# Will this change to a Trainium2 kernel pass its check?

The kernel runs 3 model parts in a row (bertl, olmo1, exaone) on the 8 cores of one Trainium2 chip. It is written with Tile and Bass and kept as a source tree under src/, which a build step joins into one file. The check builds it, runs it in the instruction-level simulator with the race detector on, and compares the outputs with a reference. The source before the change passes.

## The change

~~~diff
--- a/src/schedule.py
+++ b/src/schedule.py
@@ -28,6 +28,7 @@
 from src.olmo1.config import SLICES
 STAGES = ["start", "q0", "q1", "a1", "u0", "d0", "u1", "d1", "qa", "qb", "ab", "ga", "da", "gb0", "gb1", "gb2", "gb3", "db", "tail"]
 RINGS = {"mm": [0, 1, 2], "up": [0, 1, 2, 5], "ln": [3, 5], "pv": [5], "sc": [3, 4], "tp": [6, 7], "l3": [5, 6, 7], "sums": [3, 4, 6, 7]}
+WARM = "warm"
 SEMS = 18
 IN_ORDER = {ENG.PE, ENG.Activation, ENG.DVE, ENG.Pool, ENG.SP}
 def plan():
@@ -56,7 +57,12 @@
     yield from e_load.down_weights(cx)
 def run_order(cx, stages):
     for s in stages:
-        lead(cx.loads, s) if isinstance(s, int) else lead(s, 1)
+        if s is WARM:
+            warm(cx, 2)
+        elif isinstance(s, int):
+            lead(cx.loads, s)
+        else:
+            lead(s, 1)
 def first_layer(cx):
     scalar, vector = cx.nc.scalar.copy, cx.nc.vector.tensor_copy
     act.want(cx, act.EXP)
@@ -93,7 +99,9 @@
     norm0, project1, norm1 = b_oproj.finish(cx, 0), b_oproj.project(cx, 1), b_oproj.finish(cx, 1)
     lead(norm0, 1)
     cx.enter("u0")
-    drain(project1, norm0)
+    drain(project1)
+    warm(cx, 4, "sc")
+    drain(norm0)
     lead(norm1, 1)
     cx.stream.hold(cx.live["b_x1", 0])
     o_load.qkv_weights(cx, "lo")
@@ -105,7 +113,7 @@
     fold = o_load.fold_qkv_weights(cx)
     scalar(cx.new("o_vec")[:], cx.t["o_vec16"][:])
     drain(b_oproj.residual(cx, 0))
-    warm(cx, 4, "sc")
+    warm(cx, 6, "sc")
     up0 = b_ffn.up(cx, 0)
     drain(up0)
     cx.enter("d0")
@@ -146,11 +154,11 @@
     qkv1, norm0 = o_entry.qkv(cx, 1), o_norm.run(cx, 0)
     a123, g0 = o_attention.run(cx, (1, 2, 3)), o_ffn.gate(cx, 0, ["ab", "ga", "ga", "ga"])
     run_order(cx, [qkv1, 1, qkv1, qkv1, 1, qkv1, qkv1, 1, qkv1, qkv1, a123, 1])
-    run_order(cx, [qkv1, norm0, a123, norm0, qkv1, 1, a123, qkv1, qkv1, 1])
+    run_order(cx, [qkv1, norm0, a123, norm0, qkv1, 1, WARM, a123, WARM, qkv1, qkv1, 1])
     drain(norm0, qkv1)
     lead(cx.loads, 2)
     cx.enter("ab")
-    run_order(cx, [a123, a123, 1, a123, 1, a123, 1, g0, a123, a123, g0, a123])
+    run_order(cx, [WARM, a123, WARM, a123, 1, WARM, a123, 1, a123, 1, g0, a123, a123, g0, a123])
     drain(a123)
     run_order(cx, [g0, g0])
     cx.enter("ga")
~~~

## Review

The diff adds one warm call and enlarges another in first_layer, and adds a WARM step to run_order. This grep asks where warm is defined and which other callers and banks it has across src/.

~~~text
$ grep -rnE '\bwarm\b|def lead|def drain|"warm|RINGS|SEMS' src
src/schedule.py:12:from src.common.matmul import warm
src/schedule.py:30:RINGS = {"mm": [0, 1, 2], "up": [0, 1, 2, 5], "ln": [3, 5], "pv": [5], "sc": [3, 4], "tp": [6, 7], "l3": [5, 6, 7], "sums": [3, 4, 6, 7]}
src/schedule.py:31:SEMS = 18
src/schedule.py:37:        cx = Ctx(tc, ins, outs, stack, plan(), STAGES, RINGS)
src/schedule.py:41:        stack.enter_context(exchange.opened(cx, inbox.SIZES, drams, SEMS))
src/schedule.py:63:    warm(cx, 7)
src/schedule.py:101:    warm(cx, 6, "sc")
src/schedule.py:108:    warm(cx, 4, "sc")
src/schedule.py:142:        warm(cx, 2)
src/common/order.py:4:def drain(*stages):
src/common/order.py:12:def lead(stage, pieces):
src/common/consts.py:15:        bf("warm", (512,), first, last),
src/common/matmul.py:21:def warm(cx, n, role="mm"):
src/common/matmul.py:22:    if "warm" not in cx.t:
src/common/matmul.py:23:        cx.nc.vector.memset(cx.new("warm")[:], 0.0)
src/common/matmul.py:24:    zero, bank = cx.t["warm"], cx.bank(role, [P, 512])
~~~

The grep showed warm defined at src/common/matmul.py:21 with callers at src/schedule.py:63, 101, 108 and 142, and the warm tile spec at src/common/consts.py:15. This read asks what warm writes and how it takes its bank.

~~~text
$ cat -n src/common/matmul.py | sed -n '1,60p'
1	from src.common.dims import BF16, P
2	from src.common.order import arrived
3	def accumulate(cx, out, pairs, first=True, last=True, section=False):
4	    end = len(pairs) - 1
5	    for i, (lhsT, rhs) in enumerate(pairs):
6	        cx.last_pe = ins = cx.nc.tensor.matmul(out, lhsT, rhs, start=first and i == 0, stop=last and i == end)
7	        section or arrived(cx, ins)
8	    return ins
9	def side_by_side(cx, role, rows, chunks, banks=1):
10	    stride = 32 if rows <= 32 else 64
11	    outs = []
12	    while len(outs) < chunks:
13	        group = [cx.bank(role, [P, 512]) for _ in range(banks)]
14	        outs += [group[i % banks][at : at + rows, :] for i, at in enumerate(range(0, P, stride))]
15	    return outs[:chunks]
16	def accumulate_chunks(cx, outs, steps):
17	    for i, (lhsT, rhs) in enumerate(steps):
18	        for n, out in enumerate(outs):
19	            cx.last_pe = cx.nc.tensor.matmul(out, lhsT, rhs(n), start=i == 0, stop=i == len(steps) - 1)
20	            arrived(cx, cx.last_pe)
21	def warm(cx, n, role="mm"):
22	    if "warm" not in cx.t:
23	        cx.nc.vector.memset(cx.new("warm")[:], 0.0)
24	    zero, bank = cx.t["warm"], cx.bank(role, [P, 512])
25	    for i in range(n):
26	        cx.nc.tensor.matmul(bank[:], zero[:, :P], zero[:], start=i == 0, stop=i == n - 1)
27	def flip(cx, src, blocks, tokens, evacuate, group=8):
28	    per = min(blocks, 1024 // tokens, group)
29	    view = src.rearrange("t (p k) -> t k p", k=blocks)
30	    for k0 in range(0, blocks, per):
31	        n = min(per, blocks - k0)
32	        bank = cx.bank("tp", [P, per, tokens], dtype=BF16)
33	        for i in range(n):
34	            cx.nc.tensor.transpose(bank[:, i, :], view[:, k0 + i, :], cx.t["ident"][:tokens, :tokens])
35	        evacuate(bank[:, :n, :], k0, n)
~~~

The definition of warm was located at src/common/matmul.py:21, and the tile spec in src/common/consts.py takes first and last stages as its bounds. This read asks during which stages the warm tile is live, since the change now uses it in later stages.

~~~text
$ cat -n src/common/consts.py | sed -n '1,40p'
1	from concourse import bass
2	from src.common.arena import bf, f32
3	from src.common.dims import ALU, BF16, CORES, DIE, OWN, P
4	PAD = 2 * OWN
5	BIAS = 64
6	RESID = 3 * OWN
7	def plan(first, last):
8	    return [
9	        bf("ident", (P,), first, last),
10	        bf("fold", (2 * PAD + OWN,), first, last),
11	        bf("fold2", (RESID,), first, last),
12	        bf("resid", (RESID,), first, last),
13	        bf("mine", (P,), first, last, OWN),
14	        bf("ones", (P,), first, last),
15	        bf("warm", (512,), first, last),
16	        f32("power", (OWN,), first, last),
17	    ]
18	def diagonal(g, ap, width, base=0, fill=1.0, step=-1):
19	    g.affine_select(out=ap, in_=ap, compare_op=ALU.not_equal, fill=fill, base=base, pattern=[[step, width]], channel_multiplier=1)
20	def build(cx):
21	    nc, g = cx.nc, cx.nc.gpsimd
22	    ident, fold, fold2, resid, ones = (cx.new(n) for n in ("ident", "fold", "fold2", "resid", "ones"))
23	    g.memset(ident[:], 0.0)
24	    diagonal(g, ident[:], P)
25	    g.memset(fold[:], 0.0)
26	    for r in range(CORES):
27	        diagonal(g, fold[:, PAD : PAD + OWN], OWN, base=-OWN * r)
28	    g.memset(fold2[:], 0.0)
29	    for j in range(2):
30	        rows = slice(j * DIE * OWN, (j + 1) * DIE * OWN)
31	        g.tensor_copy(fold2[rows, j * OWN : (j + 1) * OWN], fold[rows, PAD : PAD + OWN])
32	    g.memset(resid[:], 0.0)
33	    diagonal(g, resid[:], RESID)
34	    g.memset(resid[BIAS : BIAS + 1, :], 1.0)
35	    nc.vector.memset(ones[:], 1.0)
36	    nc.vector.memset(cx.new("power")[:], -0.5)
37	def build_mine(cx):
38	    nc, mine = cx.nc, cx.new("mine")
39	    store = nc.dram_tensor("ident_store", [P, P], BF16)
40	    nc.gpsimd.dma_start(out=store[:, :], in_=cx.t["ident"][:])
~~~

The grep listed warm calls at src/schedule.py:63, 101, 108 and 142, without their stages. This read asks in which stage the calls at lines 63 and 101 stand and what surrounds them.

~~~text
$ cat -n src/schedule.py | sed -n '28,107p'
28	from src.olmo1.config import SLICES
29	STAGES = ["start", "q0", "q1", "a1", "u0", "d0", "u1", "d1", "qa", "qb", "ab", "ga", "da", "gb0", "gb1", "gb2", "gb3", "db", "tail"]
30	RINGS = {"mm": [0, 1, 2], "up": [0, 1, 2, 5], "ln": [3, 5], "pv": [5], "sc": [3, 4], "tp": [6, 7], "l3": [5, 6, 7], "sums": [3, 4, 6, 7]}
31	SEMS = 18
32	IN_ORDER = {ENG.PE, ENG.Activation, ENG.DVE, ENG.Pool, ENG.SP}
33	def plan():
34	    return inbox.plan("start", "tail") + consts.plan("start", "tail") + b_plan.buffers() + o_plan.buffers() + e_plan.buffers()
35	def run(tc, ins, outs):
36	    with ExitStack() as stack:
37	        cx = Ctx(tc, ins, outs, stack, plan(), STAGES, RINGS)
38	        cx.y0 = [tc.nc.dram_tensor(f"y0_{s}", [CORES, 48, 1024], BF16) for s in range(2)]
39	        cx.y1 = tc.nc.dram_tensor("y1_0", [CORES, 16, 2048], BF16)
40	        drams = [d[:, :, :] for d in [*cx.y0, cx.y1]]
41	        stack.enter_context(exchange.opened(cx, inbox.SIZES, drams, SEMS))
42	        stack.enter_context(tc.manual_schedule(engines=IN_ORDER))
43	        both_last(cx, second_layer(cx, first_layer(cx)))
44	def loads(cx):
45	    yield from o_load.tables(cx)
46	    yield from e_load.past(cx, "k")
47	    yield from o_load.o_weights(cx)
48	    for s in range(SLICES):
49	        yield from o_load.gate_weights(cx, s)
50	    yield from o_load.down_weights(cx)
51	    yield from e_load.qkv_weights(cx)
52	    yield from e_load.past(cx, "v")
53	    yield from e_load.o_weights(cx)
54	    for n in ("gate", "up"):
55	        yield from e_load.gate_weights(cx, n)
56	    yield from e_load.down_weights(cx)
57	def run_order(cx, stages):
58	    for s in stages:
59	        lead(cx.loads, s) if isinstance(s, int) else lead(s, 1)
60	def first_layer(cx):
61	    scalar, vector = cx.nc.scalar.copy, cx.nc.vector.tensor_copy
62	    act.want(cx, act.EXP)
63	    warm(cx, 7)
64	    consts.build(cx)
65	    cx.loads = loads(cx)
66	    b_load.first(cx)
67	    b_load.o_weights(cx)
68	    b_load.up_weights(cx)
69	    o_load.vectors(cx, cx.nc.sync)
70	    e_load.vectors(cx, cx.nc.sync)
71	    b_wdown = b_load.down_weights(cx)
72	    lead(b_wdown, 1)
73	    cx.core = cx.nc.gpsimd.partition_id()
74	    b_load.residuals(cx, 0)
75	    b_load.residuals(cx, 1)
76	    consts.build_mine(cx)
77	    o_load.constants(cx)
78	    cx.enter("q0")
79	    qkv0 = b_qkv.run(cx, 0)
80	    lead(qkv0, 3)
81	    b_load.vectors(cx, "qvec", vector)
82	    drain(qkv0)
83	    cx.enter("q1")
84	    mixes, qkv1 = b_attention.run(cx), b_qkv.run(cx, 1)
85	    for pieces in (2, 1, 1, 2, 1, 1):
86	        lead(mixes, 1)
87	        lead(qkv1, pieces)
88	    drain(qkv1, mixes)
89	    cx.stream.hold(cx.live["b_mix", 1])
90	    drain(b_wdown)
91	    b_load.vectors(cx, "fvec", scalar)
92	    drain(b_oproj.project(cx, 0))
93	    norm0, project1, norm1 = b_oproj.finish(cx, 0), b_oproj.project(cx, 1), b_oproj.finish(cx, 1)
94	    lead(norm0, 1)
95	    cx.enter("u0")
96	    drain(project1, norm0)
97	    lead(norm1, 1)
98	    cx.stream.hold(cx.live["b_x1", 0])
99	    o_load.qkv_weights(cx, "lo")
100	    o_load.qkv_weights(cx, "hi")
101	    warm(cx, 6, "sc")
102	    drain(norm1)
103	    e_load.tables(cx)
104	    e_load.constants(cx)
105	    fold = o_load.fold_qkv_weights(cx)
106	    scalar(cx.new("o_vec")[:], cx.t["o_vec16"][:])
107	    drain(b_oproj.residual(cx, 0))
~~~

The warm tile is planned from start to tail by src/schedule.py:34, its first use at line 63 stands before consts.build, and warm takes one bank per call from ring mm (0, 1, 2) or sc (3, 4). The hazards are a live mm bank in stages qb or ab taken by the rotation, a live sc bank in u0 or d0, a PE order cycle, and a shifted ring parity. The import in src/common/consts.py:2 names src/common/arena.py: how are slots and banks issued there?

~~~text
$ cat -n src/common/arena.py | sed -n '35,110p'
35	    placed, offsets = [], {}
36	    for b in order:
37	        lo, hi = at[b.first], at[b.last]
38	        assert lo <= hi, b.name
39	        pos = 0
40	        for start, end in sorted((s, e) for s, e, first, last in placed if first <= hi and lo <= last):
41	            if pos + b.nbytes <= start:
42	                break
43	            pos = max(pos, end)
44	        offsets[b.name] = pos
45	        placed.append((pos, pos + b.nbytes, lo, hi))
46	    return max(end for _, end, _, _ in placed), offsets
47	class Arena:
48	    def __init__(self, tc, stack, bufs, stages, rings):
49	        self.plan = {b.name: b for b in bufs}
50	        assert len(self.plan) == len(bufs), "two buffers of one name"
51	        used = pack(bufs, stages)
52	        assert used <= SBUF_BYTES, f"the plan needs {used} bytes a partition"
53	        self.sbuf = stack.enter_context(tc.sbuf_pool(name="arena", bufs=1))
54	        self.psum = stack.enter_context(tc.psum_pool(name="banks", bufs=1))
55	        self.rings, self.turn, self.count = rings, dict.fromkeys(rings, 0), 0
56	        self.stages, self.stage = stages, 0
57	    def enter(self, stage):
58	        assert self.stages.index(stage) >= self.stage, stage
59	        self.stage = self.stages.index(stage)
60	    def alive(self, name):
61	        b = self.plan[name]
62	        assert self.stages.index(b.first) <= self.stage <= self.stages.index(b.last), (name, self.stages[self.stage])
63	        return b
64	    def new(self, name):
65	        b = self.alive(name)
66	        return self.sbuf.tile([b.parts, *b.free], b.dtype, offset=b.offset, name=name)
67	    def slot(self, name):
68	        turn = self.turn.setdefault(name, 0)
69	        self.turn[name] += 1
70	        count = sum(n.rpartition(".")[0] == name for n in self.plan)
71	        return self.new(f"{name}.{turn % count}")
72	    def bank(self, role, shape, dtype=F32):
73	        ring = self.rings[role]
74	        at = ring[self.turn[role] % len(ring)]
75	        self.turn[role] += 1
76	        self.count += 1
77	        size = 4 if dtype == F32 else 2
78	        for d in shape[1:]:
79	            size *= d
80	        assert size <= BANK_BYTES, shape
81	        return self.psum.tile(shape, dtype, offset=at * BANK_BYTES, name=f"{role}{self.count}")
82	def ring(make, name, slots, *rest):
83	    return [make(f"{name}.{i}", *rest) for i in range(slots)]
84	def bf(name, free, first, last, parts=P):
85	    return Buf(name, free, BF16, first, last, parts)
86	def f32(name, free, first, last, parts=P):
87	    return Buf(name, free, F32, first, last, parts)
~~~

Lines 95 to 107 of src/schedule.py showed project1 and norm0 drained together, with norm1 led once before the second warm. This read asks how the second layer interleaves qkv1, norm0, a123 and g0 at the places where WARM is inserted.

~~~text
$ cat -n src/schedule.py | sed -n '107,175p'
107	    drain(b_oproj.residual(cx, 0))
108	    warm(cx, 4, "sc")
109	    up0 = b_ffn.up(cx, 0)
110	    drain(up0)
111	    cx.enter("d0")
112	    down0 = b_ffn.down(cx, 0, ("dve", "act"))
113	    cx.stream.hold(cx.live["b_x1", 1])
114	    lead(cx.loads, 6)
115	    drain(b_oproj.residual(cx, 1), down0, some(fold, 3))
116	    cx.enter("u1")
117	    up1 = b_ffn.up(cx, 1)
118	    run_order(cx, [up1, up1, fold, up1, fold, up1, fold])
119	    drain(up1)
120	    act.want(cx, act.EXP)
121	    return fold
122	def second_layer(cx, fold):
123	    f0, n0 = b_finish.run(cx, 0), o_entry.norm(cx, 0)
124	    cx.enter("d1")
125	    d1 = b_ffn.down(cx, 1, ("act", "act"))
126	    cx.stream.hold(cx.live["b_sums", 0])
127	    run_order(cx, [f0, 4, d1, f0, d1, d1, n0])
128	    keys = e_keys.turn(cx, "ddaaaaaa")
129	    drain(d1, n0, fold, o_load.turn_tables(cx))
130	    lead(keys, 2)
131	    cx.stream.hold(cx.live["o_n", 0])
132	    lead(cx.loads, 4)
133	    cx.enter("qa")
134	    qkv0 = o_entry.qkv(cx, 0)
135	    f1, n1 = b_finish.run(cx, 1), o_entry.norm(cx, 1)
136	    run_order(cx, [f1, f1, *[qkv0] * 3, keys, *[qkv0] * 3, keys, n1, *[qkv0] * 3, keys, *[qkv0] * 3, keys])
137	    drain(n1, qkv0, keys)
138	    cx.enter("qb")
139	    a0 = o_attention.run(cx, (0,))
140	    for _ in range(4):
141	        lead(a0, 1)
142	        warm(cx, 2)
143	    drain(a0)
144	    cx.stream.hold(cx.live["o_n", 1])
145	    lead(cx.loads, 2)
146	    qkv1, norm0 = o_entry.qkv(cx, 1), o_norm.run(cx, 0)
147	    a123, g0 = o_attention.run(cx, (1, 2, 3)), o_ffn.gate(cx, 0, ["ab", "ga", "ga", "ga"])
148	    run_order(cx, [qkv1, 1, qkv1, qkv1, 1, qkv1, qkv1, 1, qkv1, qkv1, a123, 1])
149	    run_order(cx, [qkv1, norm0, a123, norm0, qkv1, 1, a123, qkv1, qkv1, 1])
150	    drain(norm0, qkv1)
151	    lead(cx.loads, 2)
152	    cx.enter("ab")
153	    run_order(cx, [a123, a123, 1, a123, 1, a123, 1, g0, a123, a123, g0, a123])
154	    drain(a123)
155	    run_order(cx, [g0, g0])
156	    cx.enter("ga")
157	    n1 = o_norm.run(cx, 1)
158	    run_order(cx, [g0, 1, g0] * 4 + [n1, n1, g0, n1])
159	    drain(g0)
160	    return n1
161	def both_last(cx, n1):
162	    cx.enter("da")
163	    drain(n1, o_ffn.down(cx, 0))
164	    b_finish.output(cx)
165	    weave(second_group(cx), third_layer(cx))
166	    end = e_ffn.finish(cx)
167	    lead(end, 2)
168	    drain(o_finish.run(cx, 3))
169	    o_finish.send(cx, 2, 3)
170	    drain(end)
171	    for j in (2, 3):
172	        o_finish.store(cx, j)
173	def second_group(cx):
174	    slots = ["gb0", "gb1", "gb2", "gb3"]
175	    gate, y1 = o_ffn.gate(cx, 1, slots), o_finish.run(cx, 0)
~~~

The warm body at src/common/matmul.py:24 obtains its bank with cx.bank. This grep asks for the list of bank requests and of yields in src/olmo1.

~~~text
$ grep -rnE '\.bank\(|side_by_side\(|\byield\b' src/olmo1
src/olmo1/norm.py:15:        banks = side_by_side(cx, ("tp", "sums")[g], rows, per, banks=2)
src/olmo1/norm.py:20:        yield
src/olmo1/norm.py:27:    yield
src/olmo1/norm.py:39:    yield
src/olmo1/finish.py:15:    nc, bank = cx.nc, cx.bank(("mm", "sc")[j > 1], [P, 512])
src/olmo1/finish.py:28:    yield
src/olmo1/attention.py:10:        live[i, h] = scores = cx.bank("sc", [P, (i + 1) * P])
src/olmo1/attention.py:27:        bank = cx.bank("pv", [P, P])
src/olmo1/attention.py:38:    yield from pipeline(units, (0, score), (0, exp), (1, divide), (2, turn), (3, mixing), (4, output))
src/olmo1/attention.py:45:        cx.pipe.copy("project", ("act", "dve", "act", "act")[n], cx.bank("mm", [P, 512]), pairs, part[:], [mix, *weights], part)
src/olmo1/ffn.py:22:            bank, sums = cx.bank("mm", [P, at]), []
src/olmo1/ffn.py:28:            yield
src/olmo1/ffn.py:52:        cx.pipe.copy("down", ("dve", "act")[n % 2], cx.bank("mm", [P, 512]), pairs, part[:], used, part)
src/olmo1/ffn.py:65:        yield
src/olmo1/load.py:17:    yield
src/olmo1/load.py:21:        src, dst, bank = cx.t["o_turn16"], cx.new(f"o_{n}"), cx.bank("tp", [P, P, TILES])
src/olmo1/load.py:26:        yield
src/olmo1/load.py:44:        yield
src/olmo1/load.py:46:    yield from by_block(cx, "o_wo", "olmo1_w_o", range(HEADS))
src/olmo1/load.py:51:        yield from pieces(cx, f"o_w{n}.{s}", [src[:, k : k + KHALF] for k in (0, KHALF)])
src/olmo1/load.py:53:    yield from by_block(cx, "o_wdown", "olmo1_w_down", range(KF))
src/olmo1/load.py:56:    yield from pieces(cx, name, [src[k] for k in blocks])
src/olmo1/entry.py:15:    yield
src/olmo1/entry.py:22:    yield
src/olmo1/entry.py:35:        banks = [cx.bank("mm", [P, width]) for _ in "qkv"]
src/olmo1/entry.py:49:                yield
src/olmo1/entry.py:54:    yield
src/olmo1/entry.py:66:    swapped = cx.bank("sc", [P, width])
~~~

src/common/arena.py:72-81 shows bank choosing purely by turn, with no check that the bank is free, so a new tile can be given the bytes of one still in use. src/olmo1/entry.py:35 requests three mm banks, the whole ring, ahead of a yield at line 49. At what pieces of qkv1 do these banks stay open, and does WARM fall among them?

~~~text
$ cat -n src/olmo1/entry.py | sed -n '10,85p'
10	    for i in range(2):
11	        norm.feed(x[:, i * 512 : (i + 1) * 512])
12	    norm.close(EPS)
13	    n, nT = cx.new(f"o_n.{g}"), cx.new(f"o_nT.{g}")
14	    norm.norm(n[:], x[:])
15	    yield
16	    per, batches = KHALF // NORMED_PARTS[g], []
17	    def out(bank, k0, c):
18	        nc.vector.tensor_copy(nT[:, k0 : k0 + c, :], bank[:, :, ROWS - own(g) :])
19	        batches.append((normed_in(cx, g, k0 // per), nT[:, k0 : k0 + c, :]))
20	    flip(cx, n, KHALF, ROWS, out, group=per)
21	    cx.live["o_n", g] = cx.ex.spread(*batches) if g else cx.ex.gather(*batches[0], "R p k t -> S p R k t")
22	    yield
23	def by_sender(ap):
24	    return ap.rearrange("p (j r i) -> p r j i", r=CORES, i=OWN)
25	def gathered(ap):
26	    return ap.rearrange("p (r j i) -> p r j i", r=CORES, i=OWN)
27	def qkv(cx, g):
28	    nc, t, at = cx.nc, cx.t, span(g)
29	    if g == 0:
30	        for n in ("o_qT", "o_kT", "o_v"):
31	            cx.new(n)
32	    width = at.stop - at.start
33	    late = []
34	    for h in range(HEADS):
35	        banks = [cx.bank("mm", [P, width]) for _ in "qkv"]
36	        for half in range(2):
37	            for part, (n, scale) in enumerate((("o_qT", SCALE), ("o_kT", 1.0), ("o_v", 1.0))):
38	                cols = slice((part * HEADS + h) * E, (part * HEADS + h + 1) * E)
39	                blocks = range(half * KHALF // 2, (half + 1) * KHALF // 2)
40	                pairs = [(t["o_wqkv"][:, k, cols], normed_block(cx, g, k)) for k in blocks]
41	                if half:
42	                    raw = cx.arena.slot("o_raw")
43	                    evacuate = lambda bank: nc.scalar.mul(by_sender(raw[:, :width]), gathered(bank), scale)
44	                    operands = [t["o_wqkv"], t[NORMED[g]]]
45	                    cx.pipe.run("qkv", "act", banks[part], pairs, evacuate, operands, [raw], first=False)
46	                    late.append((n, raw[:, :width], h))
47	                else:
48	                    accumulate(cx, banks[part][:], pairs, last=False)
49	                yield
50	                if len(late) > (2, 1)[g] or late and not half:
51	                    place(cx, g, *late.pop(0))
52	    for one in late:
53	        place(cx, g, *one)
54	    yield
55	def place(cx, g, n, raw, h):
56	    t, at = cx.t, span(g)
57	    if n == "o_v":
58	        tiles = slice(GROUPS[g][0], GROUPS[g][-1] + 1)
59	        turn(cx, raw, t[n][:, tiles, h * E : (h + 1) * E], len(GROUPS[g]), cx.nc.scalar.copy)
60	    else:
61	        rotate(cx, raw, t[n][:, h, at], at)
62	def rotate(cx, raw, dst, at):
63	    v, t = cx.nc.vector, cx.t
64	    width = at.stop - at.start
65	    turned, scaled = (cx.arena.slot(n)[:, :width] for n in ("o_turn", "o_scaled"))
66	    swapped = cx.bank("sc", [P, width])
67	    cx.nc.tensor.matmul(swapped[:], t["o_swap"][:], raw, start=True, stop=True)
68	    v.tensor_tensor(scaled, raw, t["o_cos"][:, at], ALU.mult)
69	    v.tensor_tensor(turned, swapped[:], t["o_sin"][:, at], ALU.mult)
70	    v.tensor_tensor(dst, scaled, turned, ALU.add)
~~~

The stage lists at src/schedule.py:148-149 lead qkv1 one piece at a time, and lead counts pieces in src/common/order.py, found by the first grep. This read asks what one led piece is, and what arrived adds to the order.

~~~text
$ cat -n src/common/order.py | sed -n '1,60p'
1	SENDS = "sends"
2	def arrived(cx, ins):
3	    cx.tc.declare_no_dep(ins.ins, group=SENDS, reason="the arrivals count this core's own copy")
4	def drain(*stages):
5	    for s in stages:
6	        for _ in s:
7	            pass
8	def weave(*stages):
9	    left = list(stages)
10	    while left:
11	        left = [s for s in left if next(s, left) is not left]
12	def lead(stage, pieces):
13	    for _ in range(pieces):
14	        next(stage, None)
15	def some(stage, pieces):
16	    for _ in range(pieces):
17	        yield next(stage, None)
18	def pipeline(units, *phases):
19	    last = max(lag for lag, _ in phases)
20	    for step in range(len(units) + last):
21	        for lag, phase in phases:
22	            if 0 <= step - lag < len(units):
23	                phase(*units[step - lag])
24	        yield
~~~

Each head takes three mm banks at src/olmo1/entry.py:35 and yields six times at line 49. Before WARM, src/schedule.py:148-149 leads qkv1 seven plus two, nine pieces, six plus three: the second head's q, k and v banks have their first halves (last=False) and wait for the second. Lines so far do not show how Tile treats a tile placed over one used again later. Where does lib/concourse decide overlap, release and waiting?

~~~text
$ grep -rnE 'overlap|deadlock|def (release|tile|_release|alloc)|released|use.after|stale|manual_schedule' lib/concourse/tile.py
(library or docs, not printed)
~~~

The grep pointed in lib/concourse/tile.py to line 1581 for the tile method, line 93 for a deadlock text and line 2147 for overlaps, without yet the rule. This grep asks whether docs/ states what becomes of an older tile at the same offset that is still accessed after a new one is made.

~~~text
$ grep -rnE 'offset=|overlap|same (offset|bytes|place)|deadlock|older tile|after (its|the) (release|slot)|releas' docs
(library or docs, not printed)
~~~

The docs grep answered only in part: docs/trainium-docs/programming-models/02-tile.md line 29 says a tile may be put at a byte offset and names a section on tile offsets. This grep in that file asks what happens when a new tile covers an older one's bytes and the older one is accessed afterwards on the same in-order engine.

~~~text
$ grep -rnE 'offset|[Dd]eadlock|earlier tile|older|in.order|[Cc]ycle|same bytes' docs/trainium-docs/programming-models/02-tile.md
(library or docs, not printed)
~~~

The file 02-tile.md answered it: a tile's first write waits until tiles written earlier on its bytes had their last use, and in a manual_schedule region, where the listed engines keep the written order, the compile stops as a deadlock if an instruction waits for a slot and nothing but an instruction written behind it on the same engine would free that slot. Src lines 148-149 put WARM after nine qkv1 pieces, with three mm banks half accumulated. HEADS and cx.pipe.run were not read. Does the check stop with that cycle?

## Verdict

1. The change adds and resizes warm calls. Each takes one bank by turn (src/common/matmul.py:24). src/common/arena.py:72-81 does not test whether the bank is free.
2. The tile warm lives from start to tail (src/schedule.py:34, src/common/consts.py:15), so the later reads are covered.
3. src/olmo1/entry.py:35 takes three mm banks per head; ring mm is banks 0, 1, 2 (src/schedule.py:30). Six pieces follow: three first halves (line 48, last=False), then three second halves with first=False on the same banks (line 45).
4. src/schedule.py:148 leads seven qkv1 pieces and line 149 two before the first WARM: nine, six plus three. All three banks of the second head are then open. Before the change a piece of a123 stood between these and the second halves, and no warm.
5. The new WARM takes one of these banks, whichever the turn. Its first matmul on PE must wait for the older tile's last use. That use is a second-half accumulation, likely on PE, and its later evacuation. Both are issued after the warm. IN_ORDER (line 32) keeps PE in written order, so each waits for the other. This weighs most and fires: deadlock at the build.
6. Open: the sc warm after project1 in u0, sc banks held by norm0 or norm1, and the WARM steps in stage ab beside the attention project banks were not followed. HEADS, likely more than one, was not read either. They weigh less than step 5.

Forecast: deadlock.

## The check

~~~text
tile_stack_bertl_olmo1_exaone.py: 41 modules, 1833 lines
E   concourse.bass_interp.DeadlockException: Deadlock detected!
E   Tile mm119_9038 (needed by I-9039, InstMatmult from src/common/matmul.py:26) is waiting for a slot of tag 'offset=0 bytes=2048 bufs=1 align_bytes=32' of pool 'banks' (bufs=1); all of that tag's slots are held by mm111_8961.
E   If the tiles on a line above must be live at the same time, raise bufs= for their tag or give some of them another tag.
E   If tiles on the same bytes must be live at the same time, give one of them other bytes, for example with offset= or a larger ring window.
Core 0 deadlocked waiting for tile slot mm119_9038 (space=PSUM, bytes=262144, tag=Some("offset=0 bytes=2048 bufs=1 align_bytes=32_banks_98")) in I-9039
(cores stuck: [0]; every core's waits and its program are in check.log)
1 failed
~~~

## Finding the cause

The check stopped at the build with the cycle: the tile mm119_9038 of src/common/matmul.py:26 waits for offset 0, held by mm111_8961. A bank free at both WARM steps of stage qb is needed. This read asks when src/olmo1/attention.py takes its sc, pv and mm banks and when it last uses them.

~~~text
$ cat -n src/olmo1/attention.py | sed -n '1,50p'
1	from src.common import softmax
2	from src.common.dims import P
3	from src.common.matmul import accumulate
4	from src.common.order import pipeline
5	from src.olmo1.config import E, HEADS
6	from src.olmo1.plan import part_in
7	def run(cx, tiles):
8	    nc, t, live, sums = cx.nc, cx.t, {}, cx.ex.set()
9	    def score(i, h):
10	        live[i, h] = scores = cx.bank("sc", [P, (i + 1) * P])
11	        at = slice(i * P, (i + 1) * P)
12	        nc.tensor.matmul(scores[:], t["o_qT"][:, h, at], t["o_kT"][:, h, : at.stop], start=True, stop=False)
13	        nc.tensor.matmul(scores[:, at], t["ident"][:], t["o_mask"][:], start=False, stop=True)
14	    def exp(i, h):
15	        raw, col = cx.arena.slot("o_raw_p"), cx.arena.slot("o_col")
16	        softmax.exp(cx, live[i, h][:], raw[:, : (i + 1) * P], col)
17	        live[i, h] = raw, col
18	    def divide(i, h):
19	        prob, (raw, col) = cx.arena.slot("o_p"), live[i, h]
20	        softmax.divide(cx, prob[:, : (i + 1) * P], raw[:, : (i + 1) * P], col)
21	        live[i, h] = prob
22	    def turn(i, h):
23	        probT = cx.arena.slot("o_pT")
24	        softmax.turn(cx, live[i, h], probT[:, : i + 1, :], i + 1, (nc.vector.tensor_copy, nc.scalar.copy)[h])
25	        live[i, h] = probT
26	    def mixing(i, h):
27	        bank = cx.bank("pv", [P, P])
28	        accumulate(cx, bank[:], [(t["o_v"][:, k, h * E : (h + 1) * E], live[i, h][:, k, :]) for k in range(i + 1)])
29	        if h == 0:
30	            live[i] = cx.arena.slot("o_mix")
31	        nc.vector.tensor_copy(live[i][:, h, :], bank[:])
32	    def output(i, h):
33	        if h == HEADS - 1:
34	            project(cx, i, live[i], sums)
35	            if i == tiles[-1]:
36	                sums.close()
37	    units = [(i, h) for h in range(HEADS) for i in tiles]
38	    yield from pipeline(units, (0, score), (0, exp), (1, divide), (2, turn), (3, mixing), (4, output))
39	def project(cx, j, mix, sums):
40	    for n in range(4):
41	        part = cx.arena.slot("o_part")
42	        at = slice(n * 512, (n + 1) * 512)
43	        weights = [cx.t[f"o_wo.{h}"] for h in range(HEADS)]
44	        pairs = [(mix[:, h, :], w[:, at]) for h, w in enumerate(weights)]
45	        cx.pipe.copy("project", ("act", "dve", "act", "act")[n], cx.bank("mm", [P, 512]), pairs, part[:], [mix, *weights], part)
46	        sums.scatter(part_in(cx, j)[:, at], part[:], "R (S i) n -> S (R i) n")
~~~

The grep for bank requests listed side_by_side at src/olmo1/norm.py:15 with roles tp and sums, ahead of a yield at line 20. This read asks whether norm0 keeps those banks open over its yields, and which banks they are.

~~~text
$ cat -n src/olmo1/norm.py | sed -n '1,45p'
1	from src.common.consts import fold_window
2	from src.common.dims import ALU, OWN, P
3	from src.common.matmul import accumulate_chunks, flip, side_by_side
4	from src.common.norms import Layer, inverse_root, power
5	from src.olmo1.config import EPS, GROUPS, KD, own
6	from src.olmo1.plan import ROWS, TOGETHER, VEC, hidden_in, part_in, rows_out
7	def run(cx, g):
8	    nc, t, rows = cx.nc, cx.t, own(g)
9	    norm, x1 = Layer(cx, f"o_n2.{g}"), cx.new(f"o_x16.{g}")
10	    at = lambda n: slice(n * 512, (n + 1) * 512)
11	    steps = [(t["ident"][:ROWS, ROWS - rows : ROWS], lambda n: t[f"b_y0.{g}"][:, at(n % 2)])]
12	    steps += [(fold_window(cx, i, rows), lambda n, j=j: part_in(cx, j)[:, at(n)]) for i, j in enumerate(GROUPS[g])]
13	    per = 4 if rows <= 32 else 2
14	    for first in range(0, 4, per):
15	        banks = side_by_side(cx, ("tp", "sums")[g], rows, per, banks=2)
16	        accumulate_chunks(cx, banks, [(w, lambda n, x=x: x(first + n)) for w, x in steps])
17	        for n, bank in enumerate(banks):
18	            norm.feed(bank)
19	            nc.scalar.copy(x1[:, at(first + n)], bank)
20	        yield
21	    m, banks = cx.new(f"o_m.{g}"), []
22	    cx.new(f"o_hT.{g}")
23	    norm.close(EPS, (inverse_root, power)[g])
24	    norm.norm(m[:, : 3 * 512], x1[:, : 3 * 512])
25	    norm.shift()
26	    norm.norm_act(m[:, 3 * 512 :], x1[:, 3 * 512 :])
27	    yield
28	    flip(cx, m, KD, rows, lambda *bank: banks.append(bank))
29	    at, batches = 0, []
30	    for part, tiles in enumerate(TOGETHER[g]):
31	        tokens, hT = tiles * OWN, rows_out(cx, g, part)
32	        for bank, k0, c in banks:
33	            gain = t["o_vec"][:, VEC["g_m"] + k0 : VEC["g_m"] + k0 + c]
34	            scale = gain.unsqueeze(2).to_broadcast([P, c, tokens])
35	            nc.vector.tensor_tensor(hT[:, k0 : k0 + c, :], bank[:, :, at : at + tokens], scale, ALU.mult)
36	        batches.append((hidden_in(cx, g, part), hT))
37	        at += tokens
38	    cx.live["o_h", g] = cx.ex.spread(*batches, whole=True) if g else cx.ex.gather(*batches[0], "R p k t -> S p R k t")
39	    yield
~~~

Both src/olmo1/entry.py:45 and src/olmo1/attention.py:45 pass banks to cx.pipe, which has not been seen. This grep asks where the pipe is defined and which lines call its run, copy or flush.

~~~text
$ grep -rnE 'class .*Pipe|pipe\b.*=|def (run|copy|flush|step)\(|pipe\.(flush|close)|HEADS *=|HEADS,|^def turn' src
src/olmo1/norm.py:7:def run(cx, g):
src/olmo1/config.py:5:HEADS = 2
src/olmo1/plan.py:4:from src.olmo1.config import D, E, GROUPS, HALF, HEADS, KD, KF, KHALF, QKV, SLICES, T, TILES, own
src/olmo1/plan.py:16:        *ring(bf, "o_wo", HEADS, (D,), "a1", "ab"),
src/olmo1/plan.py:26:        bf("o_qT", (HEADS, T), "qa", "ab"),
src/olmo1/plan.py:27:        bf("o_kT", (HEADS, T), "qa", "ab"),
src/olmo1/plan.py:32:        *ring(bf, "o_mix", 4, (HEADS, P), "qb", "ab"),
src/olmo1/finish.py:14:def run(cx, j):
src/olmo1/attention.py:7:def run(cx, tiles):
src/olmo1/load.py:4:from src.olmo1.config import E, HALF, HEADS, KD, KF, KHALF, SLICES, TILES
src/olmo1/load.py:18:def turn_tables(cx):
src/olmo1/entry.py:5:from src.olmo1.config import E, EPS, GROUPS, HEADS, KHALF, SCALE, own, span
src/olmo1/entry.py:45:                    cx.pipe.run("qkv", "act", banks[part], pairs, evacuate, operands, [raw], first=False)
src/bertl/finish.py:8:def run(cx, s):
src/bertl/attention.py:7:def run(cx):
src/bertl/ffn.py:46:        cx.pipe.copy("down", engines[n], bank, pairs[early:], part[:, at], used, part, first=not early)
src/bertl/qkv.py:5:def run(cx, s):
src/schedule.py:36:def run(tc, ins, outs):
src/common/pipe.py:2:class Pipe:
src/common/pipe.py:6:    def run(self, name, engine, bank, pairs, evacuate, operands, results, **how):
src/common/pipe.py:18:    def copy(self, name, engine, bank, pairs, out, operands, result, **how):
src/common/context.py:18:        self.stream, self.pipe, self.last_pe = Stream(self), Pipe(self), None
src/common/softmax.py:10:def turn(cx, prob, dst, blocks, copy):
src/exaone/config.py:9:HEADS = G + 1
src/exaone/plan.py:3:from src.exaone.config import B, CHUNKS, D, E, G, HEADS, KD, KF, PAD, PIECES, QKV
src/exaone/plan.py:24:        *[f32(f"e_rope{n}", (HEADS, 2, E // 2), "u0", "gb3", B) for n in "ab"],
src/exaone/plan.py:35:        f32("e_sq", (HEADS, E), "gb1", "gb2", B),
src/exaone/plan.py:37:        f32("e_rot", (HEADS, E), "gb1", "gb2", B),
src/exaone/plan.py:38:        f32("e_qk", (HEADS, E), "gb1", "gb2", B),
src/exaone/attention.py:8:def run(cx):
src/exaone/qkv.py:4:from src.exaone.config import B, E, EPS, G, HEADS, KD, PAD, QKV
src/exaone/qkv.py:10:def run(cx):
src/exaone/qkv.py:33:    nc.vector.tensor_tensor(sq[:], heads, ms[:, 2].unsqueeze(2).to_broadcast([B, HEADS, E]), ALU.mult)
src/exaone/keys.py:3:def turn(cx, engines):
~~~

The message names mm111 as the holder and mm119 as the waiting tile, without the source line of the holder. This grep asks what else check.log says of these two tiles and of their instructions.

~~~text
$ grep -rnE 'mm111_8961|mm119_9038|I-9039|I-896[0-9]' check.log
2:Core 0, ins I-9040, InstMatmult from src/common/matmul.py:26 deadlocked waiting for instruction I-9039, InstMatmult from src/common/matmul.py:26 to start in instruction I-9040
307:Core 0, ins I-9173, InstMatmult from src/common/matmul.py:26 deadlocked waiting for instruction I-9039, InstMatmult from src/common/matmul.py:26 to start in instruction I-9173
309:Core 0, ins I-9174, InstMatmult from src/common/matmul.py:26 deadlocked waiting for instruction I-9039, InstMatmult from src/common/matmul.py:26 to start in instruction I-9174
55010:Core 0, ins I-19129, BassTilePoolBoundary (release boundary of pool banks) from src/schedule.py:37 deadlocked waiting for instruction I-9039, InstMatmult from src/common/matmul.py:26 to complete in instruction I-19129
63590:Core 0, ins I-19130, BassTilePoolBoundary (release boundary of pool arena) from src/schedule.py:37 deadlocked waiting for instruction I-9039, InstMatmult from src/common/matmul.py:26 to complete in instruction I-19130
69546:Core 0, ins I-20684, BassTileRelease from test_sim_stack_bertl_olmo1_exaone.py::865 deadlocked waiting for instruction I-9039, InstMatmult from src/common/matmul.py:26 to complete in instruction I-20684
76239:Core 0 deadlocked waiting for tile slot mm119_9038 (space=PSUM, bytes=262144, tag=Some("offset=0 bytes=2048 bufs=1 align_bytes=32_banks_98")) in instruction I-9039
86423:I-9062:  PE Matmult out=[sym_ap(mm111_8961)] in=[sym_ap(in_s0_101), sym_ap(o_wqkv_4123)] start_tensor_calc=False stop_tensor_calc=False tile_size=(128, 128) tile_position=(0, 0)  layer=timed_kernel
86424:I-9063:  PE Matmult no_sync_deps=[I-9062] out=[sym_ap(mm111_8961)] in=[sym_ap(in_s0_101), sym_ap(o_wqkv_4123)] start_tensor_calc=False stop_tensor_calc=False tile_size=(128, 128) tile_position=(0, 0)  layer=timed_kernel
86425:I-9064:  PE Matmult no_sync_deps=[I-9063] out=[sym_ap(mm111_8961)] in=[sym_ap(in_s0_101), sym_ap(o_wqkv_4123)] start_tensor_calc=False stop_tensor_calc=False tile_size=(128, 128) tile_position=(0, 0)  layer=timed_kernel
86426:I-9065:  PE Matmult no_sync_deps=[I-9064] out=[sym_ap(mm111_8961)] in=[sym_ap(in_s0_101), sym_ap(o_wqkv_4123)] start_tensor_calc=False stop_tensor_calc=True tile_size=(128, 128) tile_position=(0, 0)  update:S[pipe_pe_act]++1 layer=timed_kernel
86428:I-9067: ACT Activation no_sync_deps=[I-9066] out=[sym_ap(o_raw.3_9059)] in=[sym_ap(mm111_8961), 0, 0.088388348, 0] func=ActivationFunctionType.Identity  update:S[pipe_act]++1 layer=timed_kernel
86904:I-9866:  PL RemoteWaitInc deps=[I-6208,I-6183,I-7492,I-7341,I-8952,I-8373,I-6435,I-6460,I-7744,I-7719,I-5806,I-6838,I-6687,I-7996,I-8902,I-7971,I-2962,I-6939,I-6184,I-6033,I-7065,I-7342,I-8374,I-8223,I-6436,I-9079,I-8475,I-8903,I-7720,I-7569,I-8601,I-6663,I-6688,I-9029,I-7972,I-6940,I-6915,I-6034,I-7066,I-5883,I-
[cut]
~~~

Check.log shows I-9062 to I-9065 on PE writing mm111_8961 after I-9039, so the held tile is the half-accumulated one; HEADS is 2. The sc banks close within each piece in src/olmo1/attention.py:10-16 and entry.py:66-69. This read asks whether the pipe keeps any bank open after its call.

~~~text
$ cat -n src/common/pipe.py | sed -n '1,40p'
1	from src.common.matmul import accumulate
2	class Pipe:
3	    def __init__(self, cx):
4	        self.cx, alloc, nc = cx, cx.tc.alloc_semaphore, cx.nc
5	        self.engines = {e: (q, alloc(f"pipe_pe_{e}"), alloc(f"pipe_{e}")) for e, q in (("act", nc.scalar), ("dve", nc.vector))}
6	    def run(self, name, engine, bank, pairs, evacuate, operands, results, **how):
7	        self.sums(name, engine, bank, [(bank[:], pairs, how)], evacuate, operands, results)
8	    def sums(self, name, engine, bank, sums, evacuate, operands, results):
9	        queue, pe, copied = self.engines[engine]
10	        done = {(pe, 1): [t[:] for t in operands], (copied, 1): [t[:] for t in (bank, *results)]}
11	        with self.cx.tc.tile_critical(name=name, done=done) as section:
12	            for out, pairs, how in sums:
13	                last = accumulate(self.cx, out, pairs, section=True, **how)
14	            last.then_inc(pe, 1)
15	            queue.wait_ge(pe, 1)
16	            evacuate(bank).then_inc(copied, 1)
17	        self.cx.last_pe = section
18	    def copy(self, name, engine, bank, pairs, out, operands, result, **how):
19	        copy = self.cx.nc.scalar.copy if engine == "act" else self.cx.nc.vector.tensor_copy
20	        self.run(name, engine, bank, pairs, lambda b: copy(out, b[:]), operands, [result], **how)
~~~

The change also puts a warm on ring sc between project1 and norm0 in stage u0, left open in the verdict. This grep asks which bank requests and yields stand in src/bertl, so as to see whether norm0 holds one of banks 3 and 4 there.

~~~text
$ grep -rnE '\.bank\(|side_by_side\(|\byield\b|^def ' src/bertl
src/bertl/plan.py:6:def buffers():
src/bertl/plan.py:41:def mix_in(cx, s):
src/bertl/plan.py:43:def x1_in(cx, s, part):
src/bertl/plan.py:46:def part_in(cx, s):
src/bertl/finish.py:8:def run(cx, s):
src/bertl/finish.py:10:    norm, banks = Layer(cx, f"b_n2.{s}"), side_by_side(cx, "ln", MINE, 2)
src/bertl/finish.py:17:    yield
src/bertl/finish.py:24:    yield
src/bertl/finish.py:25:def output(cx):
src/bertl/finish.py:28:def store(cx, s):
src/bertl/attention.py:7:def run(cx):
src/bertl/attention.py:11:        live[s, h, i] = scores = cx.bank("sc", [P, N])
src/bertl/attention.py:28:            live[s] = cx.bank("pv", [P, N])
src/bertl/attention.py:35:    yield from pipeline(units, (0, score), (0, exp), (1, divide), (2, turn), (3, mixing))
src/bertl/attention.py:36:def send(cx, s, out):
src/bertl/ffn.py:6:def up(cx, s):
src/bertl/ffn.py:9:    banks = [cx.bank("up", [P, 2, HERE]) for _ in range(KF // 2)]
src/bertl/ffn.py:26:                yield
src/bertl/ffn.py:28:            yield
src/bertl/ffn.py:29:def gelu(cx, hid, f, bank):
src/bertl/ffn.py:33:def down(cx, s, engines):
src/bertl/ffn.py:41:        pairs, bank = [(hid[:, f, :P], rows[f][:, at]) for f in range(KF)], cx.bank("mm", [P, HALF])
src/bertl/ffn.py:47:        yield
src/bertl/ffn.py:48:    third, bank = cx.arena.slot("b_last"), cx.bank("mm", [P, HALF])
src/bertl/ffn.py:59:    yield
src/bertl/load.py:7:def inputs(cx):
src/bertl/load.py:9:def first(cx):
src/bertl/load.py:19:def o_weights(cx):
src/bertl/load.py:25:def up_weights(cx):
src/bertl/load.py:27:def down_weights(cx):
src/bertl/load.py:29:    yield from pieces(cx, "b_wdown", [src[:, f : f + KF // 2] for f in (0, KF // 2)])
src/bertl/load.py:30:def columns_of(cx, queue, n):
src/bertl/load.py:33:def vectors(cx, n, copy):
src/bertl/load.py:35:def residuals(cx, s):
src/bertl/qkv.py:5:def run(cx, s):
src/bertl/qkv.py:11:        yield
src/bertl/qkv.py:17:        cx.pipe.run("qk", "dve", cx.bank("mm", [P, N]), pairs, evacuate, [t[w], xT], [dst, t["b_qvec"]])
src/bertl/qkv.py:18:        yield
src/bertl/qkv.py:19:    bank = cx.bank("mm", [P, TILES, P])
src/bertl/qkv.py:23:            yield
(49 lines in all)
~~~

The pipe makes each product and its evacuation one section, so it keeps no bank open. The src/bertl list ended at 40 of 49 lines, before any oproj file; ring ln holds bank 3 of ring sc. This grep asks where norm0 and project1 come from, and which banks they request around their yields.

~~~text
$ grep -rnE 'def (finish|project|residual)|side_by_side|cx\.bank|yield|matmul|accumulate|norm\.|flip' src/bertl/oproj.py
4:from src.common.matmul import accumulate_chunks, flip, side_by_side
6:def project(cx, s):
8:    cx.live["b_ln", s] = norm, banks = Layer(cx, f"b_n1.{s}"), side_by_side(cx, "up", MINE, 2, banks=2)
12:    accumulate_chunks(cx, banks, steps)
14:        norm.feed(bank)
15:    yield
16:def finish(cx, s):
19:    norm.close(EPS)
20:    norm.shift()
22:    norm.norm(normed[:, :HALF], banks[0])
23:    norm.norm_act(normed[:, HALF:], banks[1])
24:    yield
35:    flip(cx, normed, KD, MINE, out, group=KD // PARTS)
40:    yield
41:def residual(cx, s):
45:    yield
~~~

The loads step beside WARM in src/schedule.py:148-153. This grep asks which bank requests src/exaone makes, and whether one on ring sc or pv belongs to a load.

~~~text
$ grep -rnE '\.bank\(|side_by_side\(' src/exaone
src/exaone/sums.py:16:    bank = cx.bank("l3", [P, QUARTER])
src/exaone/sums.py:35:    bank = cx.bank("l3", [P, KD, B])
src/exaone/sums.py:46:    ms = cx.bank("l3", [P, B])
src/exaone/attention.py:10:    banks = [cx.bank("sc", [P, B, HALF, G]) for _ in range(2)]
src/exaone/attention.py:35:    sums = cx.bank("l3", [P, BG])
src/exaone/attention.py:38:    out = cx.bank("l3", [P, B // 2, G])
src/exaone/attention.py:68:    turned = cx.bank("l3", [BG, P], dtype=m16.dtype)
src/exaone/attention.py:73:    bank = cx.bank("l3", [B, G])
src/exaone/ffn.py:10:        bank, part = cx.bank("l3", [P, KF * P]), cx.new(f"e_sum{n}")
src/exaone/ffn.py:17:    bank = cx.bank("l3", [P, 2, KF, B])
src/exaone/ffn.py:35:        bank = cx.bank("l3", [B, per, KD])
src/exaone/qkv.py:15:    tiles, sums = cx.bank("l3", [P, QKV]), cx.new("e_qkv4")
src/exaone/qkv.py:22:    bank = cx.bank("l3", [B, QKV])
src/exaone/qkv.py:45:    bank = cx.bank("l3", [P, G, B], dtype=BF16)
src/exaone/keys.py:7:        bank = cx.bank("tp", [P, 2 * per, P], dtype=BF16)
~~~

src/bertl/oproj.py:8 takes its banks from ring up (0, 1, 2, 5), so the sc warm in u0 does not meet them. The sc requests in src/exaone stand in its attention alone, not in a load. In qb and ab the sc banks seen are closed inside their piece. Does WARM on ring sc build, and do all outputs still match?

The message names mm119_9038, a warm bank from src/common/matmul.py:26, waiting for offset 0, held by mm111_8961. src/schedule.py leads qkv1 nine pieces before the first WARM of stage qb. HEADS is 2 and each head has six pieces (src/olmo1/entry.py:34-49), so the second head has three of its six done: its q, k and v banks fill ring mm (0, 1, 2) with open sums. check.log shows I-9062 to I-9065 on PE still adding to mm111_8961, and the ACT read I-9067 after them. PE runs in written order, so I-9065, which stands behind I-9039, waits for it, while I-9039 waits for the slot held by mm111_8961. The line warm(cx, 2) that the change added to run_order, with the default role mm, set it off.

~~~diff
--- a/src/schedule.py
+++ b/src/schedule.py
@@ -58,7 +58,7 @@
 def run_order(cx, stages):
     for s in stages:
         if s is WARM:
-            warm(cx, 2)
+            warm(cx, 2, "sc")
         elif isinstance(s, int):
             lead(cx.loads, s)
         else:
~~~

The kernel likely builds, since the sc banks of place and score have their last use inside the piece that takes them, ahead of the next WARM on PE. All warm matmuls of the change stay. The outputs likely match the reference, as no warm bank is read. The changed turn of ring sc likely costs small waits at most.

~~~text
tile_stack_bertl_olmo1_exaone.py: 41 modules, 1833 lines
Relative error of output 0 in the simulator: 4.140e-03
Relative error of output 1 in the simulator: 7.400e-03
Relative error of output 2 in the simulator: 1.053e-02
1 passed
~~~

## Why

The first WARM of stage qb comes after nine pieces of qkv1. Each head has six (src/olmo1/entry.py:34-49), so the second head's q, k and v tiles fill ring mm, banks 0, 1 and 2, with half-finished sums. The warm took ring mm by default, and its tile mm119_9038 needed offset 0, held by mm111_8961. PE keeps the written order, and I-9062 to I-9065, which finish that sum, stand behind the warm matmul I-9039, so the build stopped with a deadlock. With only the ring of the WARM steps changed to sc, the check passed. The patch moved the WARM steps of stage ab too; the runs do not show whether those would have held on mm. A warm between the halves of the second head's sums failed on ring mm, which those sums filled, and held on ring sc.

Read before the verdict: src/common/matmul.py:1-60, src/common/consts.py:1-40, src/schedule.py:28-107, src/common/arena.py:35-110, src/schedule.py:107-175, src/olmo1/entry.py:10-85, src/common/order.py:1-60.
